# Will this change to a Trainium2 kernel pass its check?

The kernel runs 3 model parts in a row (gptneo, yuan, nllbd) on the 8 cores of one Trainium2 chip. It is written with Tile and Bass and kept as a source tree under src/, which a build step joins into one file. The check builds it, runs it in the instruction-level simulator with the race detector on, and compares the outputs with a reference. The source before the change passes.

## The change

~~~diff
--- a/src/common/vectors.py
+++ b/src/common/vectors.py
@@ -3,6 +3,7 @@
          "nllbd_g_c": (64, 8), "nllbd_b_c": (72, 8), "nllbd_g_m": (80, 8), "nllbd_b_m": (88, 8)}
 BIASES = {"gptneo_b_up": (0, 8), "nllbd_b_up": (8, 4), "nllbd_b_q": (12, 1), "nllbd_b_k": (13, 1), "nllbd_b_v": (14, 1),
           "nllbd_b_cq": (15, 1), "nllbd_b_ck": (16, 1), "nllbd_b_cv": (17, 1)}
+ROWS = {v: at - 8 for v, (at, _) in BIASES.items() if at >= 8}
 EARLY = ("gptneo_g_m", "gptneo_b_m", "gptneo_b_up")
 EARLY_GAINS, EARLY_BIASES = 32, 8
 def place(arena):
--- a/src/nllbd/claim.py
+++ b/src/nllbd/claim.py
@@ -1,4 +1,4 @@
-ON_DVE = ("n_stat", "n_xn", "n_h", "n_q", "n_p", "n_pt", "n_mt", "n_hid", "n_part", "n_ys", "n_out0", "n_out1")
+ON_DVE = ("n_stat", "n_xn", "n_h", "n_q", "n_p", "n_pt", "n_mt", "n_hid", "n_part", "n_ys", "n_out0", "n_out1", "n_t", "n_qkv")
 ON_ACT = ("n_e", "n_xn", "n_h", "n_hid", "n_part")
 def run(k):
     for n in ON_DVE:
--- a/src/nllbd/config.py
+++ b/src/nllbd/config.py
@@ -6,9 +6,9 @@
 TURN_BANKS = (2, 3)
 MEM_BANKS = (4, 5, 6)
 CK_BANK, CV_BANK = 7, 4
-QKV_BANKS = (4, 5, 6)
+PRODUCT_BANK = 6
 SELF_BANK, SELF_TURN, SELF_MIX = 7, 2, 3
-CQ_BANK, CROSS_BANKS, CROSS_TURN, CROSS_MIX = 6, (4, 5), (2, 3), 7
+CROSS_BANKS, CROSS_TURN, CROSS_MIX = (4, 5), (2, 3), 7
 ON_DVE = 5
 WARM_BANK = 7
 UP_BANKS, DOWN_BANKS, SUM_BANK = (4, 5), (6, 7), 4
--- a/src/nllbd/cross.py
+++ b/src/nllbd/cross.py
@@ -1,19 +1,15 @@
-from src.common import soft, warm
-from src.nllbd import mixing
-from src.nllbd.config import CQ_BANK, CROSS_BANKS, CROSS_MIX, CROSS_TURN, MEM_TILES, TILES
-from src.nllbd.self_in import query
-def run(k, tiles, landed):
-    nc, pe, h = k.nc, k.pe, k.sb("n_h")
-    out = k.bank(CQ_BANK)[:, 0:128]
-    pe.wait(landed)
-    for t in range(TILES):
-        pe.wait(tiles[t])
-        m = nc.tensor.matmul(out=out, lhsT=k.sb("n_wcq")[:, t, :], rhs=h[:, t, :], start=t == 0, stop=t == TILES - 1)
-    q = query(k, out, "nllbd_b_cq", pe.mark(m))
-    pe.wait(q)
+from src.common import evac, soft, turn, warm
+from src.nllbd import mixing, raw
+from src.nllbd.config import CROSS_BANKS, CROSS_MIX, CROSS_TURN, MEM_TILES, PRODUCT_BANK, TURN_BANKS
+def run(k, tiles, minus, root):
+    nc, pe, rows = k.nc, k.pe, k.sb("n_qkv")
+    out = k.bank(PRODUCT_BANK)[:, 0:128]
+    pe.wait(raw.applied(k, rows[:, 0:128], out, 384, 128, raw.products(k, tiles, ("cq",), out, None), minus, root))
+    q = turn.blocks(k, TURN_BANKS[0], [rows[:, 0:128]])
+    pe.wait(evac.copy(k, k.dve, k.sb("n_q")[:], k.half(TURN_BANKS[0])[:, 0:128], q))
     s = [k.bank(b)[:, 0:384] for b in CROSS_BANKS]
     ready = [pe.mark(nc.tensor.matmul(out=s[i], lhsT=k.sb("n_q")[:], rhs=k.sb("n_ck")[:, i, :], start=True, stop=True)) for i in range(2)]
-    warm.run(k, CQ_BANK, 10)
+    warm.run(k, PRODUCT_BANK, 10)
     e, p, cv = k.sb("n_e"), k.sb("n_p"), k.sb("n_cv")
     ready = soft.rows(k, s, [e[:, i, :] for i in range(2)], [p[:, i, :] for i in range(2)], k.sb("n_stat")[:, 24:28], ready)
     groups = [([p[:, i, a * 128:a * 128 + 128] for a in range(MEM_TILES)], [cv[:, a, i, :] for a in range(MEM_TILES)]) for i in range(2)]
--- a/src/nllbd/loads.py
+++ b/src/nllbd/loads.py
@@ -13,17 +13,18 @@
 def memory(k, after):
     k.sp.wait(*after)
     _whole(k, "n_mem", "mem", MEM_TILES)
-    _tiled(k, ("ck", "cv"))
+    _tiled(k, ("q", "k", "v", "ck", "cv"))
 def self_weights(k, after):
-    qkv = _tiled(k, ("q", "k", "v"), after)
+    k.sp.wait(*after)
     line = _line(k, "n_bo", "o")
     _whole(k, "n_wo", "w_o", TILES)
-    return qkv, line
+    _tiled(k, ("cq",))
+    return line
 def cross_weights(k, after):
-    q, = _tiled(k, ("cq",), after)
+    k.sp.wait(*after)
     line = _line(k, "n_bco", "co")
     _whole(k, "n_wco", "w_co", TILES)
-    return q, line
+    return line
 def mlp_weights(k, after):
     up = k.stream.load("n_up", k.ins["nllbd_w_up"].rearrange("(p k) n -> p k n", k=TILES), after=after)
     return up, _whole(k, "n_down", "w_down", HIDDEN)
--- a/src/nllbd/memory.py
+++ b/src/nllbd/memory.py
@@ -1,7 +1,7 @@
 from src.common import evac, turn
 from src.common.vectors import bias
 from src.common.kinds import FN, OP
-from src.nllbd.config import CK_BANK, CV_BANK, MEM_BANKS, MEM_TILES, TILES
+from src.nllbd.config import CK_BANK, CV_BANK, MEM_BANKS, MEM_TILES, SCALE, TILES
 def turned(k):
     mem, memt, points = k.sb("n_mem"), k.sb("n_memt"), []
     for a in range(MEM_TILES):
@@ -22,9 +22,10 @@
     p = k.pe.mark(m)
     ck, b = k.sb("n_ck"), bias(k, "nllbd_b_ck")
     k.dve.wait(p)
-    k.dve.mark(nc.vector.tensor_scalar(out=ck[0:64, 0, :], in0=out[0:64], scalar1=b[0:64], scalar2=None, op0=OP.add))
+    k.dve.mark(nc.vector.tensor_scalar(out=ck[0:64, 0, :], in0=out[0:64], scalar1=b[0:64], scalar2=SCALE, op0=OP.add, op1=OP.mult))
     k.act.wait(p)
-    k.act.mark(nc.scalar.activation(out=ck[64:128, 1, :], in_=out[64:128], func=FN.Identity, bias=b[64:128], scale=1.0))
+    k.act.wait(k.act.mark(nc.scalar.mul(out=k.sb("n_bck")[64:128], in_=b[64:128], mul=SCALE)))
+    k.act.mark(nc.scalar.activation(out=ck[64:128, 1, :], in_=out[64:128], func=FN.Identity, bias=k.sb("n_bck")[64:128], scale=SCALE))
     out = k.bank(CV_BANK)[:, 0:384].rearrange("p (a f) -> p a f", a=MEM_TILES)
     for a in range(MEM_TILES):
         for t in range(TILES):
--- a/src/nllbd/plan.py
+++ b/src/nllbd/plan.py
@@ -7,6 +7,7 @@
                ("n_kp", [128, 2, 128], BF), ("n_vp", [128, 2, 128], BF))
     arena.plan("flow", 0, ("n_xn", [128, 1024], BF), ("n_h", [128, 8, 128], BF), ("n_q", [128, 128], BF), ("n_e", [128, 2, 384], F32), ("n_p", [128, 2, 384], BF),
                ("n_pt", [128, 6, 128], BF), ("n_mt", [128, 128], BF), ("n_hid", [128, 4, 128], BF), ("n_part", [128, 8, 128], BF), ("n_ys", [128, 128], BF),
-               ("n_out0", [128, 512], BF), ("n_out1", [128, 512], BF), ("n_y1", [128, 2048], BF), ("n_stat", [128, 32], F32))
+               ("n_out0", [128, 512], BF), ("n_out1", [128, 512], BF), ("n_y1", [128, 2048], BF), ("n_stat", [128, 32], F32), ("n_shift", [128, 16], F32),
+               ("n_gw", [128, 512], F32), ("n_bw", [128, 512], F32), ("n_t", [128, 384], F32), ("n_qkv", [128, 384], BF), ("n_bck", [128, 1], F32))
     arena.plan("mail", 16 * KB, ("mixa", [128, 8, 128], BF), ("mixc", [128, 8, 128], BF), ("parts1", [128, 8, 128], BF), ("y2", [128, 8, 128], BF))
 
--- /dev/null
+++ b/src/nllbd/raw.py
@@ -0,0 +1,64 @@
+from src.common import evac, norm, turn, warm
+from src.common.consts import EPS
+from src.common.kinds import FN, OP
+from src.common.vectors import GAINS, ROWS, gain
+from src.nllbd.config import TILES, TURN_BANKS, WARM_BANK
+from src.nllbd.residual import banks
+HALF = TILES // 2
+def constants(k, which, names, at, bank):
+    nc, pe, n = k.nc, k.pe, 128 * len(names)
+    out = k.bank(bank)
+    for dest, vector in (("n_gw", "nllbd_g_" + which), ("n_bw", "nllbd_b_" + which)):
+        col, _ = GAINS[vector]
+        for j, name in enumerate(names):
+            w, part = k.sb("n_w" + name), out[:, j * 128:j * 128 + 128]
+            for t in range(TILES):
+                v = k.sb("gains_b")[:, col + t:col + t + 1].broadcast_to([128, 128])
+                m = nc.tensor.matmul(out=part, lhsT=v, rhs=w[:, t, :], start=j == t == 0, stop=False, skip_group_check=True)
+            if dest == "n_bw" and name != "v":
+                row = ROWS["nllbd_b_" + name]
+                pick = k.sb("ident")[0:10, row:row + 1].broadcast_to([10, 128])
+                m = nc.tensor.matmul(out=part, lhsT=pick, rhs=k.sb("bias_rows1")[:], start=False, stop=False, skip_group_check=True)
+        p = evac.copy(k, k.dve, k.sb(dest)[:, at:at + n], out[:, 0:n], pe.mark(m))
+        pe.wait(p)
+def shift_by(k, rows, ready):
+    nc, dve, stat = k.nc, k.dve, k.sb("n_shift")
+    for i, piece in enumerate(rows):
+        dve.wait(ready)
+        p = dve.mark(nc.vector.bn_stats(out=stat[:, 4 + 6 * i:10 + 6 * i], in_=piece))
+    dve.wait(p)
+    dve.wait(dve.mark(nc.vector.bn_aggr(out=stat[:, 0:2], in_=stat[:, 4:4 + 6 * len(rows)])))
+    return dve.mark(nc.vector.tensor_scalar(out=stat[:, 2:3], in0=stat[:, 0:1], scalar1=-1.0, scalar2=None, op0=OP.mult))
+def turned(k, which, ready, shifted, warmth):
+    nc, act, dve = k.nc, k.act, k.dve
+    x, xb, h, stat, shift = banks(k), k.sb("n_xn"), k.sb("n_h"), k.sb("n_stat"), k.sb("n_shift")
+    halves = [xb[:, 0:512], xb[:, 512:1024]]
+    dve.wait(ready[0], shifted)
+    first = dve.mark(nc.vector.tensor_scalar(out=halves[0], in0=x[0], scalar1=shift[:, 0:1], scalar2=None, op0=OP.subtract))
+    act.wait(ready[1], shifted)
+    second = act.mark(nc.scalar.activation(out=halves[1], in_=x[1], func=FN.Identity, bias=shift[:, 2:3], scale=1.0))
+    warm.run(k, WARM_BANK, warmth)
+    k.pe.wait(first, second)
+    low = turn.blocks(k, TURN_BANKS[0], [xb[:, t::TILES] for t in range(HALF)])
+    high = turn.blocks(k, TURN_BANKS[1], [xb[:, t::TILES] for t in range(HALF, TILES)])
+    p = norm.moments(k, halves, stat, [first, second])
+    dve.wait(p)
+    minus = dve.mark(nc.vector.tensor_scalar(out=stat[:, 3:4], in0=stat[:, 0:1], scalar1=-1.0, scalar2=None, op0=OP.mult))
+    g = gain(k, "nllbd_g_" + which)
+    tiles = turn.scaled_dve(k, TURN_BANKS[0], h, g[:, 0:HALF], None, low) + turn.scaled_act(k, TURN_BANKS[1], h[:, HALF:TILES, :], g[:, HALF:TILES], None, high)
+    return tiles, minus, norm.inverse_root(k, stat[:, 2:3], stat[:, 1:2], EPS["nllbd"], p)
+def products(k, tiles, names, out, landed):
+    for j, name in enumerate(names):
+        k.pe.wait(landed)
+        for t in range(TILES):
+            k.pe.wait(tiles[t])
+            m = k.nc.tensor.matmul(out=out[:, j * 128:j * 128 + 128], lhsT=k.sb("n_h")[:, t, :], rhs=k.sb("n_w" + name)[:, t, :],
+                                   start=j == t == 0, stop=t == TILES - 1, skip_group_check=True)
+    return k.pe.mark(m)
+def applied(k, out, product, at, n, ready, minus, root):
+    nc, dve, stat, t = k.nc, k.dve, k.sb("n_stat"), k.sb("n_t")[:, 0:n]
+    dve.wait(ready, minus)
+    p = dve.mark(nc.vector.scalar_tensor_tensor(out=t, in0=k.sb("n_gw")[:, at:at + n], scalar=stat[:, 3:4], in1=product, op0=OP.mult, op1=OP.add))
+    dve.wait(p, root)
+    return dve.mark(nc.vector.scalar_tensor_tensor(out=out, in0=t, scalar=stat[:, 2:3], in1=k.sb("n_bw")[:, at:at + n], op0=OP.mult, op1=OP.add))
+
--- a/src/nllbd/self_in.py
+++ b/src/nllbd/self_in.py
@@ -1,30 +1,23 @@
-from src.common.vectors import bias
+from src.common import evac, turn
 from src.common.kinds import FN, OP
-from src.nllbd.config import QKV_BANKS, SCALE, TILES
-def query(k, source, name, ready):
-    k.dve.wait(ready)
-    return k.dve.mark(k.nc.vector.tensor_scalar(out=k.sb("n_q")[:], in0=source, scalar1=bias(k, name), scalar2=SCALE, op0=OP.add, op1=OP.mult))
-def run(k, tiles, landed):
-    nc, pe, act, h = k.nc, k.pe, k.act, k.sb("n_h")
-    banks = [k.bank(b)[:, 0:128] for b in QKV_BANKS]
-    done = []
-    for i, n in enumerate("qkv"):
-        w = k.sb("n_w" + n)
-        pe.wait(landed[i])
-        for t in range(TILES):
-            pe.wait(tiles[t])
-            a, b = (h, w) if n == "v" else (w, h)
-            m = nc.tensor.matmul(out=banks[i], lhsT=a[:, t, :], rhs=b[:, t, :], start=t == 0, stop=t == TILES - 1)
-        done.append(pe.mark(m))
-    q = query(k, banks[0], "nllbd_b_q", done[0])
-    act.wait(done[1])
-    k.dve.wait(done[1])
-    b, kp = bias(k, "nllbd_b_k"), k.sb("n_kp")
-    kp = (act.mark(nc.scalar.activation(out=kp[0:64, 0, :], in_=banks[1][0:64], func=FN.Identity, bias=b[0:64], scale=1.0)),
-          k.dve.mark(nc.vector.tensor_scalar(out=kp[64:128, 1, :], in0=banks[1][64:128], scalar1=b[64:128], scalar2=None, op0=OP.add)))
-    k.dve.wait(done[2])
+from src.nllbd import raw
+from src.nllbd.config import PRODUCT_BANK, SCALE, TURN_BANKS
+NAMES = ("q", "k", "v")
+def run(k, tiles, minus, root):
+    nc, rows, kp, vp = k.nc, k.sb("n_qkv"), k.sb("n_kp"), k.sb("n_vp")
+    out = k.bank(PRODUCT_BANK)[:, 0:384]
+    p = raw.applied(k, rows[:], out, 0, 384, raw.products(k, tiles, NAMES, out, None), minus, root)
+    k.pe.wait(p)
+    q = turn.blocks(k, TURN_BANKS[0], [rows[:, 0:128]])
+    key = turn.blocks(k, TURN_BANKS[1], [rows[:, 128:256]])
+    source = k.half(TURN_BANKS[1])[:, 0:128]
+    k.act.wait(key)
+    k0 = k.act.mark(nc.scalar.activation(out=kp[0:64, 0, :], in_=source[0:64], func=FN.Copy, scale=SCALE))
+    q = evac.copy(k, k.dve, k.sb("n_q")[:], k.half(TURN_BANKS[0])[:, 0:128], q)
+    k.dve.wait(key)
+    k1 = k.dve.mark(nc.vector.tensor_scalar(out=kp[64:128, 1, :], in0=source[64:128], scalar1=SCALE, scalar2=None, op0=OP.mult))
+    k.pool.wait(p)
     for i in range(2):
-        own = slice(i * 64, i * 64 + 64)
-        vp = k.dve.mark(nc.vector.tensor_copy(out=k.sb("n_vp")[:, i, own], in_=banks[2][:, own]))
-    return q, kp, vp
+        v = k.pool.mark(nc.gpsimd.tensor_copy(out=vp[:, i, i * 64:i * 64 + 64], in_=rows[:, 256 + i * 64:320 + i * 64]))
+    return q, (k0, k1), v
 
--- a/src/nllbd/self_mix.py
+++ b/src/nllbd/self_mix.py
@@ -1,6 +1,6 @@
 from src.common import soft, warm
 from src.nllbd import mixing
-from src.nllbd.config import QKV_BANKS, SELF_BANK, SELF_MIX, SELF_TURN
+from src.nllbd.config import PRODUCT_BANK, SELF_BANK, SELF_MIX, SELF_TURN
 def mask(k):
     k.nc.tensor.matmul(out=k.bank(SELF_BANK)[:, 0:256], lhsT=k.sb("ident")[:], rhs=k.sb("mask")[:], start=True, stop=False)
 def run(k, q, kp, vp):
@@ -8,7 +8,7 @@
     k.pe.wait(q, *kp)
     m = k.nc.tensor.matmul(out=s, lhsT=k.sb("n_q")[:], rhs=k.sb("n_kp")[:].rearrange("p h r -> p (h r)"), start=False, stop=True)
     point = k.pe.mark(m)
-    warm.run(k, QKV_BANKS[0], 10)
+    warm.run(k, PRODUCT_BANK, 10)
     pr = [p[:, i, 0:128] for i in range(2)]
     ready = soft.rows(k, [s[:, i * 128:i * 128 + 128] for i in range(2)], [e[:, i, 0:128] for i in range(2)], pr, k.sb("n_stat")[:, 24:28], [point],
                       s.rearrange("p (h r) -> p h r", h=2))
--- a/src/schedule.py
+++ b/src/schedule.py
@@ -3,8 +3,8 @@
 from src.common.kernel import Kernel
 from src.gptneo import down, loads as g_loads, norm as g_norm, plan as g_plan, reduce, up
 from src.gptneo.config import TURN_BANKS
-from src.nllbd.config import CQ_BANK, UP_BANKS, WARM_BANK
-from src.nllbd import claim, cross, finish, loads as n_loads, memory, mlp, plan as n_plan, residual, rows, self_in, self_mix
+from src.nllbd.config import PRODUCT_BANK, UP_BANKS, WARM_BANK
+from src.nllbd import claim, cross, finish, loads as n_loads, memory, mlp, plan as n_plan, raw, residual, rows, self_in, self_mix
 from src.yuan import keys, loads as y_loads, norm as y_norm, out, plan as y_plan, project, rope, scores, soften, values
 from src.yuan.config import AHEAD, CHUNKS, EARLY
 def shards(cols, rows, vec):
@@ -74,26 +74,29 @@
     with k.stage("yuan_out"):
         claim.run(k)
         out.run(k)
+        residual.begin(k)
+        shifted = raw.shift_by(k, [k.sb("y0")[:, c * 512:c * 512 + 512] for c in range(2)], None)
+        raw.constants(k, "a", self_in.NAMES, 0, PRODUCT_BANK)
         memory_turned = memory.turned(k)
-        residual.begin(k)
-        memory.projected(k, memory_turned)
     x.gather(k.arena.peek("y1")[:], k.arena.peek("y_ys")[:])
     with k.stage("nllbd_self"):
         ready = residual.add_first(k)
-        qkv, line = n_loads.self_weights(k, ready[:1])
-        tiles = rows.normed(k, residual.banks(k), "a", ready, 26)
+        line = n_loads.self_weights(k, ready[:1])
         self_mix.mask(k)
-        self_mix.run(k, *self_in.run(k, tiles, qkv))
+        self_mix.run(k, *self_in.run(k, *raw.turned(k, "a", ready, shifted, 10)))
         residual.add_bias(k, "n_bo", line)
-        warm.run(k, WARM_BANK, 36)
     x.gather(k.arena.peek("mixa")[:], k.arena.peek("n_mt")[:])
+    with k.stage("nllbd_memory"):
+        memory.projected(k, memory_turned)
+        raw.constants(k, "c", ("cq",), 384, PRODUCT_BANK)
+        warm.run(k, WARM_BANK, 8)
     with k.stage("nllbd_cross"):
         come, ready = residual.add_projected(k, "mixa", "n_wo")
-        q, line = n_loads.cross_weights(k, (come,))
-        tiles = rows.normed(k, residual.banks(k), "c", ready)
-        cross.run(k, tiles, q)
+        line = n_loads.cross_weights(k, (come,))
+        shifted = raw.shift_by(k, residual.banks(k)[:1], ready[0])
+        cross.run(k, *raw.turned(k, "c", ready, shifted, 8))
         residual.add_bias(k, "n_bco", line)
-        warm.run(k, CQ_BANK, 24)
+        warm.run(k, PRODUCT_BANK, 24)
     nc.sync.dma_start(out=outs[0][:, :], in_=k.arena.peek("y0")[:])
     x.gather(k.arena.peek("mixc")[:], k.arena.peek("n_mt")[:])
     with k.stage("yuan_rows"):
~~~

## Review

The diff retires QKV_BANKS and CQ_BANK for PRODUCT_BANK and writes bank constants into more stages. Which lines of src/nllbd name a PSUM bank, and with which numbers, so that overlaps between constants, memory products and warm matmuls can be judged?

~~~text
$ grep -rnE '_BANKS?\b|_TURN\b|_MIX\b|def bank|def half|k\.bank\(|k\.half\(' src/nllbd
src/nllbd/self_in.py:3:from src.nllbd.config import QKV_BANKS, SCALE, TILES
src/nllbd/self_in.py:9:    banks = [k.bank(b)[:, 0:128] for b in QKV_BANKS]
src/nllbd/mixing.py:11:        points.append(evac.copy(k, k.dve if g == 0 else k.act, out, k.half(turn_banks[g])[:, 0:n * 128], p))
src/nllbd/mixing.py:13:    out, terms = k.bank(mix_bank)[:, 0:128], []
src/nllbd/self_mix.py:3:from src.nllbd.config import QKV_BANKS, SELF_BANK, SELF_MIX, SELF_TURN
src/nllbd/self_mix.py:5:    k.nc.tensor.matmul(out=k.bank(SELF_BANK)[:, 0:256], lhsT=k.sb("ident")[:], rhs=k.sb("mask")[:], start=True, stop=False)
src/nllbd/self_mix.py:7:    s, e, p = k.bank(SELF_BANK)[:, 0:256], k.sb("n_e"), k.sb("n_p")
src/nllbd/self_mix.py:11:    warm.run(k, QKV_BANKS[0], 10)
src/nllbd/self_mix.py:16:    return mixing.run(k, [(pr, values)], ready, [vp], (SELF_TURN,), SELF_MIX, "nllbd_b_v")
src/nllbd/cross.py:3:from src.nllbd.config import CQ_BANK, CROSS_BANKS, CROSS_MIX, CROSS_TURN, MEM_TILES, TILES
src/nllbd/cross.py:7:    out = k.bank(CQ_BANK)[:, 0:128]
src/nllbd/cross.py:14:    s = [k.bank(b)[:, 0:384] for b in CROSS_BANKS]
src/nllbd/cross.py:16:    warm.run(k, CQ_BANK, 10)
src/nllbd/cross.py:20:    return mixing.run(k, groups, ready, [], CROSS_TURN, CROSS_MIX, "nllbd_b_cv")
src/nllbd/config.py:5:ROW_BANKS = (0, 1)
src/nllbd/config.py:6:TURN_BANKS = (2, 3)
src/nllbd/config.py:7:MEM_BANKS = (4, 5, 6)
src/nllbd/config.py:8:CK_BANK, CV_BANK = 7, 4
src/nllbd/config.py:9:QKV_BANKS = (4, 5, 6)
src/nllbd/config.py:10:SELF_BANK, SELF_TURN, SELF_MIX = 7, 2, 3
src/nllbd/config.py:11:CQ_BANK, CROSS_BANKS, CROSS_TURN, CROSS_MIX = 6, (4, 5), (2, 3), 7
src/nllbd/config.py:13:WARM_BANK = 7
src/nllbd/config.py:14:UP_BANKS, DOWN_BANKS, SUM_BANK = (4, 5), (6, 7), 4
src/nllbd/mlp.py:4:from src.nllbd.config import DOWN_BANKS, HIDDEN, TILES, UP_BANKS
src/nllbd/mlp.py:10:        out = k.bank(UP_BANKS[m // 2])[:, m % 2 * 128:m % 2 * 128 + 128]
src/nllbd/mlp.py:17:                source, bj = k.bank(UP_BANKS[m // 2])[:, j % 2 * 128:j % 2 * 128 + 128], b[:, j:j + 1]
src/nllbd/mlp.py:27:    for c, bank in enumerate(DOWN_BANKS):
src/nllbd/mlp.py:30:            i = nc.tensor.matmul(out=k.bank(bank), lhsT=hid[:, m, :], rhs=w[:, m, c * 512:c * 512 + 512], start=m == 0, stop=m == HIDDEN - 1)
src/nllbd/mlp.py:32:        k.ends(evac.copy(k, k.dve if c == 0 else k.act, out, k.bank(bank), k.pe.mark(i)), "n_part")
src/nllbd/rows.py:4:from src.nllbd.config import ON_DVE, TILES, TURN_BANKS, WARM_BANK
src/nllbd/rows.py:9:    warm.run(k, WARM_BANK, warmth)
src/nllbd/rows.py:11:    low = turn.blocks(k, TURN_BANKS[0], [xn[:, t::TILES] for t in range(ON_DVE)])
src/nllbd/rows.py:12:    high = turn.blocks(k, TURN_BANKS[1], [xn[:, t::TILES] for t in range(ON_DVE, TILES)])
src/nllbd/rows.py:13:    warm.run(k, WARM_BANK, 5)
src/nllbd/rows.py:15:    return (turn.scaled_dve(k, TURN_BANKS[0], h, g[:, 0:ON_DVE], b[:, 0:ON_DVE], low)
src/nllbd/rows.py:16:            + turn.scaled_act(k, TURN_BANKS[1], h[:, ON_DVE:TILES, :], g[:, ON_DVE:TILES], b[:, ON_DVE:TILES], high))
src/nllbd/memory.py:4:from src.nllbd.config import CK_BANK, CV_BANK, MEM_BANKS, MEM_TILES, TILES
src/nllbd/memory.py:8:        p = turn.blocks(k, MEM_BANKS[a], [mem[:, a, t::TILES] for t in range(TILES)])
src/nllbd/memory.py:10:        points.append(evac.copy(k, lane, memt[:, :, a * 128:a * 128 + 128], k.half(MEM_BANKS[a]).rearrange("p (t r) -> p t r", t=TILES), p))
src/nllbd/memory.py:19:    out = k.bank(CK_BANK)[:, 0:384]
(46 lines in all)
~~~

The lines put SELF_BANK and WARM_BANK both at bank 7, self_mix.py:5 opens a mask sum there, and the diff runs mask before raw.turned, which warms bank 7. Hazards: mask overwritten; PRODUCT_BANK 6 against MEM_BANKS 6; n_shift, n_t and n_qkv placement; dropped weight waits. What does the definition of warm cover?

~~~text
$ grep -rnE . src/common/warm.py
1:def run(k, bank, n):
2:    for _ in range(n):
3:        m = k.nc.tensor.matmul(out=k.bank(bank)[:, 0:256], lhsT=k.sb("ident")[:], rhs=k.sb("mask")[:], start=True, stop=True, skip_group_check=True)
4:    k.pe.mark(m)
~~~

The imports in self_mix.py and rows.py name turn and warm under src/common, and the diff's order puts mask first. Question: what do k.bank, k.half and stage do in src/common/kernel.py?

~~~text
$ cat -n src/common/kernel.py | sed -n '1,70p'
1	from contextlib import contextmanager
2	from src.common.arena import Arena
3	from src.common.banks import Banks
4	from src.common.lane import Lane
5	from src.common.stream import Stream
6	class Kernel:
7	    def __init__(self, tc, ins, outs, stack):
8	        nc = tc.nc
9	        self.tc, self.nc, self.ins, self.outs = tc, nc, ins, outs
10	        self.arena, self.banks = Arena(nc, stack), Banks(nc)
11	        self.sb, self.bank, self.half = self.arena.__getitem__, self.banks.floats, self.banks.halves
12	        self.pe, self.act = Lane(tc, "pe", nc.tensor), Lane(tc, "act", nc.scalar)
13	        self.dve, self.pool = Lane(tc, "dve", nc.vector), Lane(tc, "pool", nc.gpsimd)
14	        self.sp = Lane(tc, "sp", nc.sync)
15	        self.lanes = [self.pe, self.act, self.dve, self.pool, self.sp]
16	        self.section, self.done = 0, None
17	        self.stream = Stream(self)
18	        self.tables = {"exp": "natural_log_exp_and_others", "gelu": "gelu_apprx_tanh_and_others"}
19	    def lists(self, point, *tensors):
20	        self.done.setdefault((point.sem, point.value), []).extend(t[:] for t in tensors)
21	    def ends(self, point, *names):
22	        self.named.update(names)
23	        self.lists(point, *(self.arena.peek(n) for n in names))
24	    def set_apart(self):
25	        if (self.dve.sem, self.dve.count) in self.done:
26	            self.dve.mark(self.nc.vector.memset(self.sb("pad")[:, 0:1], 0.0))
27	        if (self.act.sem, self.act.count) in self.done:
28	            self.act.mark(self.nc.scalar.copy(out=self.sb("pad")[:, 1:2], in_=self.sb("eps")[:, 0:1]))
29	    def table(self, which):
30	        self.nc.scalar.preload_act_table_set(self.tables[which])
31	    @contextmanager
32	    def stage(self, name):
33	        self.section += 1
34	        self.done, self.named = {}, set()
35	        for lane in self.lanes:
36	            lane.restart(self.section)
37	        self.stream.restart()
38	        self.arena.used.clear()
39	        self.banks.used.clear()
40	        with self.tc.tile_critical(name=name, done=self.done):
41	            yield
42	            self.set_apart()
43	            last = [(lane.sem, lane.count) for lane in self.lanes if lane.count]
44	            used = [self.arena.peek(n) for n in sorted(self.arena.used - self.named)] + [self.banks.banks[i] for i in sorted(self.banks.used)]
45	            for key in last:
46	                self.done.setdefault(key, []).extend(t[:] for t in used)
~~~

warm.py:3 rewrites columns 0 to 255 with the same ident and mask product as the mask step, so values stay equal if group checks permit it; kernel.py:40 opens each stage as a tile_critical section. The diff warms WARM_BANK 7 after memory.projected, whose CK_BANK is 7, and raw.constants, in one stage. Which waits precede that overwrite?

~~~text
$ cat -n src/nllbd/memory.py | sed -n '1,45p'
1	from src.common import evac, turn
2	from src.common.vectors import bias
3	from src.common.kinds import FN, OP
4	from src.nllbd.config import CK_BANK, CV_BANK, MEM_BANKS, MEM_TILES, TILES
5	def turned(k):
6	    mem, memt, points = k.sb("n_mem"), k.sb("n_memt"), []
7	    for a in range(MEM_TILES):
8	        p = turn.blocks(k, MEM_BANKS[a], [mem[:, a, t::TILES] for t in range(TILES)])
9	        lane = k.act if a == 1 else k.dve
10	        points.append(evac.copy(k, lane, memt[:, :, a * 128:a * 128 + 128], k.half(MEM_BANKS[a]).rearrange("p (t r) -> p t r", t=TILES), p))
11	    return points
12	def clear(k):
13	    for n in ("n_ck", "n_cv", "n_kp", "n_vp"):
14	        p = k.pool.mark(k.nc.gpsimd.memset(k.sb(n)[:], 0.0))
15	    return p
16	def projected(k, ready):
17	    nc, memt = k.nc, k.sb("n_memt")
18	    k.pe.wait(*ready)
19	    out = k.bank(CK_BANK)[:, 0:384]
20	    for t in range(TILES):
21	        m = nc.tensor.matmul(out=out, lhsT=k.sb("n_wck")[:, t, :], rhs=memt[:, t, :], start=t == 0, stop=t == TILES - 1)
22	    p = k.pe.mark(m)
23	    ck, b = k.sb("n_ck"), bias(k, "nllbd_b_ck")
24	    k.dve.wait(p)
25	    k.dve.mark(nc.vector.tensor_scalar(out=ck[0:64, 0, :], in0=out[0:64], scalar1=b[0:64], scalar2=None, op0=OP.add))
26	    k.act.wait(p)
27	    k.act.mark(nc.scalar.activation(out=ck[64:128, 1, :], in_=out[64:128], func=FN.Identity, bias=b[64:128], scale=1.0))
28	    out = k.bank(CV_BANK)[:, 0:384].rearrange("p (a f) -> p a f", a=MEM_TILES)
29	    for a in range(MEM_TILES):
30	        for t in range(TILES):
31	            m = nc.tensor.matmul(out=out[:, a, :], lhsT=memt[:, t, a * 128:a * 128 + 128], rhs=k.sb("n_wcv")[:, t, :],
32	                                 start=a == t == 0, stop=t == TILES - 1, skip_group_check=True)
33	    k.dve.wait(k.pe.mark(m))
34	    for i in range(2):
35	        own = slice(i * 64, i * 64 + 64)
36	        k.dve.mark(nc.vector.tensor_copy(out=k.sb("n_cv")[:, :, i, own], in_=out[:, :, own]))
~~~

memory.py:26-27 lets ACT read bank 7 after p, and lines 18-36 hold no PE wait on that ACT mark; the diff's constants waits only a DVE copy before warm. The diff also carries memory_turned and shifted into later stages. What do wait, mark and restart do with counts and semaphores?

~~~text
$ cat -n src/common/lane.py | sed -n '1,60p'
1	from typing import NamedTuple
2	class Point(NamedTuple):
3	    sem: object
4	    value: int
5	    section: int
6	class Lane:
7	    def __init__(self, tc, name, engine):
8	        self.engine, self.sem = engine, tc.alloc_semaphore(name)
9	        self.section, self.count, self.seen = 0, 0, {}
10	    def restart(self, section):
11	        self.section, self.count, self.seen = section, 0, {}
12	    def mark(self, instruction):
13	        instruction.then_inc(self.sem, 1)
14	        self.count += 1
15	        return Point(self.sem, self.count, self.section)
16	    def wait(self, *points):
17	        for p in points:
18	            if p is not None and p.section == self.section and self.seen.get(p.sem.num, 0) < p.value:
19	                self.engine.wait_ge(p.sem, p.value)
20	                self.seen[p.sem.num] = p.value
~~~

The warm step in the diff follows constants, which calls evac.copy, and raw.turned calls turn.blocks and the scaled helpers. Question: what waits do the src/common helpers insert on behalf of PE, and does one of them name ACT?

~~~text
$ grep -rnE 'wait\(|def |mark\(|used|return' src/common
src/common/sums.py:1:def add_parts(k, out, box, n, others):
src/common/sums.py:6:    return k.pe.mark(m)
src/common/soft.py:2:def rows(k, scores, e, out, stat, ready, shared=None):
src/common/soft.py:5:    dve.wait(ready[0])
src/common/soft.py:7:        tops = [dve.mark(nc.vector.tensor_reduce(out=stat[:, 0:2], in_=shared, axis=AX.X, op=OP.max, negate=True))] * 2
src/common/soft.py:9:        dve.wait(ready[i])
src/common/soft.py:10:        tops.append(dve.mark(nc.vector.tensor_reduce(out=stat[:, i:i + 1], in_=scores[i], axis=AX.X, op=OP.max, negate=True)))
src/common/soft.py:12:        act.wait(tops[i])
src/common/soft.py:14:        p = act.mark(nc.scalar.activation(out=e[i], in_=scores[i], func=FN.Exp, bias=stat[:, i:i + 1], scale=1.0, accum_out=total))
src/common/soft.py:15:        dve.wait(p)
src/common/soft.py:16:        dve.wait(dve.mark(nc.vector.reciprocal(out=total, in_=total)))
src/common/soft.py:17:        points.append(dve.mark(nc.vector.tensor_scalar(out=out[i], in0=e[i], scalar1=total, scalar2=None, op0=OP.mult)))
src/common/soft.py:18:    return points
src/common/turn.py:2:def blocks(k, bank, sources):
src/common/turn.py:6:    return k.pe.mark(t)
src/common/turn.py:7:def scaled_dve(k, bank, out, gain, bias, ready):
src/common/turn.py:9:    dve.wait(ready)
src/common/turn.py:11:    return [dve.mark(nc.vector.tensor_scalar(out=out[:, i, :], in0=turned[:, i * 128:i * 128 + 128], scalar1=gain[:, i:i + 1],
src/common/turn.py:13:def scaled_act(k, bank, out, gain, bias, ready):
src/common/turn.py:15:    act.wait(ready)
src/common/turn.py:17:    return [act.mark(nc.scalar.activation(out=out[:, i, :], in_=turned[:, i * 128:i * 128 + 128], scale=gain[:, i:i + 1], **how(i)))
src/common/norm.py:2:def moments(k, pieces, stat, ready):
src/common/norm.py:6:        dve.wait(point)
src/common/norm.py:7:        p = dve.mark(nc.vector.bn_stats(out=raw[:, 6 * i:6 * i + 6], in_=piece))
src/common/norm.py:8:    dve.wait(p)
src/common/norm.py:9:    return dve.mark(nc.vector.bn_aggr(out=stat[:, 0:2], in_=raw))
src/common/norm.py:10:def inverse_root(k, out, value, eps, ready, scale=1.0):
src/common/norm.py:12:    act.wait(ready)
src/common/norm.py:13:    p = act.mark(nc.scalar.activation(out=out, in_=value, func=FN.Ln, bias=k.sb("eps")[:, eps:eps + 1], scale=scale))
src/common/norm.py:14:    act.wait(p)
src/common/norm.py:15:    return act.mark(nc.scalar.activation(out=out, in_=out, func=FN.Exp, scale=-0.5))
src/common/norm.py:16:def centred(k, out, x, stat, ready):
src/common/norm.py:17:    k.dve.wait(ready)
src/common/norm.py:18:    return k.dve.mark(k.nc.vector.tensor_scalar(out=out, in0=x, scalar1=stat[:, 0:1], scalar2=stat[:, 2:3], op0=OP.subtract, op1=OP.mult))
src/common/norm.py:19:def centred_halves(k, outs, pieces, stat, ready, eps):
src/common/norm.py:22:    dve.wait(ready)
src/common/norm.py:23:    minus = dve.mark(nc.vector.tensor_scalar(out=stat[:, 3:4], in0=stat[:, 0:1], scalar1=-1.0, scalar2=None, op0=OP.mult))
src/common/norm.py:25:    act.wait(root, minus)
src/common/norm.py:26:    act.wait(act.mark(nc.scalar.activation(out=stat[:, 3:4], in_=stat[:, 3:4], func=FN.Copy, scale=stat[:, 2:3])))
src/common/norm.py:27:    return first, act.mark(nc.scalar.activation(out=outs[1], in_=pieces[1], func=FN.Identity, bias=stat[:, 3:4], scale=stat[:, 2:3]))
(139 lines in all)
~~~

lane.py:18-20 skips None, points of other sections and values already waited for, and emits one wait for each remaining point, with no transitive addition; the printed part of the src/common list showed no PE wait on ACT, but it broke off before evac.copy. The diff also adds tiles to the flow plan and reads y0 in yuan_out. What does the whole schedule order around those stages?

~~~text
$ cat -n src/schedule.py | sed -n '26,103p'
26	        ident = consts.make(k)
27	        late = vectors.load_late(k)
28	        k.table("exp")
29	        spread = vectors.spread_early(k, small, ident, TURN_BANKS[1])
30	        h = g_norm.run(k, landed, spread, ident)
31	        k.table("gelu")
32	        hid, up_read = up.run(k, h, ups)
33	        key_loads = [y_loads.cache(k, "k", c, (up_read,)) for c in range(AHEAD)]
34	        y_loads.weights(k)
35	        k.table("exp")
36	        vectors.spread_late(k, late, TURN_BANKS[0])
37	        down.run(k, hid, downs)
38	    x.swap_rows(k.arena.peek("parts0")[:], k.arena.peek("g_part")[:])
39	    free, turned = {}, []
40	    with k.stage("yuan_keys"):
41	        landed = key_loads + [y_loads.cache(k, "k", c, ()) for c in range(AHEAD, CHUNKS)]
42	        for c in range(EARLY):
43	            turned.append(keys.turn_chunk(k, c, landed[c], free))
44	    with k.stage("gptneo_sum"):
45	        reduce.run(k)
46	    x.gather_rows(k.arena.peek("y0")[:], k.arena.peek("g_ys")[:])
47	    with k.stage("yuan"):
48	        for c in range(EARLY, AHEAD):
49	            turned.append(keys.turn_chunk(k, c, landed[c], free))
50	        warm.run(k, WARM_BANK, 48)
51	        tiles, root = y_norm.run(k)
52	        qk, v, projected = project.run(k, tiles, root)
53	        turned.append(keys.turn_chunk(k, AHEAD, landed[AHEAD], free))
54	        qt, new = rope.run(k, qk)
55	        k.pool.wait(projected)
56	        memory.clear(k)
57	        emptied, kept = [], []
58	        for c in range(CHUNKS):
59	            if len(turned) < CHUNKS:
60	                turned.append(keys.turn_chunk(k, len(turned), landed[len(turned)], free))
61	            scored = scores.chunk(k, c, turned[c][0], qt, emptied, kept)
62	        landed = [y_loads.cache(k, "v", c, (turned[c][1],)) for c in range(CHUNKS)]
63	        normed, diag = soften.rows(k, kept[-1], new)
64	        weights = soften.columns(k, normed)
65	        values.begin(k, v, diag)
66	        for c in range(CHUNKS):
67	            mixed = values.chunk(k, c, landed[c], weights)
68	            if c % values.HALF == values.HALF - 1:
69	                values.finish(k, c // values.HALF, mixed)
70	        y_loads.out_weights(k, mixed)
71	        n_loads.memory(k, (projected, scored, kept[-1]))
72	        warm.run(k, WARM_BANK, 44)
73	    x.gather(k.arena.peek("mix")[:], k.arena.peek("y_mt")[:].rearrange("e h t -> e (h t)"))
74	    with k.stage("yuan_out"):
75	        claim.run(k)
76	        out.run(k)
77	        memory_turned = memory.turned(k)
78	        residual.begin(k)
79	        memory.projected(k, memory_turned)
80	    x.gather(k.arena.peek("y1")[:], k.arena.peek("y_ys")[:])
81	    with k.stage("nllbd_self"):
82	        ready = residual.add_first(k)
83	        qkv, line = n_loads.self_weights(k, ready[:1])
84	        tiles = rows.normed(k, residual.banks(k), "a", ready, 26)
85	        self_mix.mask(k)
86	        self_mix.run(k, *self_in.run(k, tiles, qkv))
87	        residual.add_bias(k, "n_bo", line)
88	        warm.run(k, WARM_BANK, 36)
89	    x.gather(k.arena.peek("mixa")[:], k.arena.peek("n_mt")[:])
90	    with k.stage("nllbd_cross"):
91	        come, ready = residual.add_projected(k, "mixa", "n_wo")
92	        q, line = n_loads.cross_weights(k, (come,))
93	        tiles = rows.normed(k, residual.banks(k), "c", ready)
94	        cross.run(k, tiles, q)
95	        residual.add_bias(k, "n_bco", line)
96	        warm.run(k, CQ_BANK, 24)
97	    nc.sync.dma_start(out=outs[0][:, :], in_=k.arena.peek("y0")[:])
98	    x.gather(k.arena.peek("mixc")[:], k.arena.peek("n_mt")[:])
99	    with k.stage("yuan_rows"):
100	        finish.yuan(k)
101	    with k.stage("nllbd_mlp"):
102	        come, ready = residual.add_projected(k, "mixc", "n_wco")
103	        w_up, w_down = n_loads.mlp_weights(k, (come,))
~~~

Still from the diff's constants: does evac.copy, whose file the earlier list did not reach, wait on anything but the given point?

~~~text
$ grep -rnE . src/common/evac.py
1:def copy(k, lane, out, source, ready):
2:    lane.wait(ready)
3:    return lane.mark(k.nc.vector.tensor_copy(out=out, in_=source) if lane is k.dve else k.nc.scalar.copy(out=out, in_=source))
~~~

The diff adds six tiles to the flow plan and loads q, k and v earlier, and mail starts at 16 KB in the hunk. Question: how does src/common/arena.py place regions, and what size is flow?

~~~text
$ grep -rnE . src/common/arena.py
1:from concourse import mybir
2:from src.common.kinds import BF, F32
3:KB = 1024
4:REGIONS = {
5:    "flow": 64 * KB,
6:    "keys": 64 * KB,
7:    "near": 32 * KB,
8:    "mail": 24 * KB,
9:    "work": 16 * KB,
10:    "fixed": 7 * KB,
11:}
12:WIDTH = {BF: 2, F32: 4}
13:class Arena:
14:    def __init__(self, nc, stack):
15:        hold = stack.enter_context(nc.sbuf_tensor("arena", [128, sum(REGIONS.values())], mybir.dt.uint8))
16:        self.nc, self.start, self.tensors, self.used = nc, {}, {}, set()
17:        at = nc.lookup_mloc(hold).addr
18:        assert at % 32 == 0
19:        for region, size in REGIONS.items():
20:            self.start[region], at = at, at + size
21:    def plan(self, region, at, *rows):
22:        for name, shape, dtype in rows:
23:            size = WIDTH[dtype]
24:            for n in shape[1:]:
25:                size *= n
26:            size = -(-size // 32) * 32
27:            assert at + size <= REGIONS[region], f"{name} ends at {at + size} of {region}"
28:            self.tensors[name] = self.nc.alloc_sbuf_tensor_at(name, shape, dtype, offset=self.start[region] + at)
29:            at += size
30:    def peek(self, name):
31:        return self.tensors[name]
32:    def __getitem__(self, name):
33:        self.used.add(name)
34:        return self.tensors[name]
~~~

evac.py:1-3 waits on its given point only, so constants gives PE no ACT order. schedule.py:75-79 shows claim and out.run in the stage that now also writes n_shift, n_gw and n_bw; arena.py:5 gives flow 64 KB. Which tiles do the plan lines of src/ place at those flow offsets, and where lie n_wq, n_wk and n_wv?

~~~text
$ grep -rnE 'arena\.plan|^ +\("[a-z0-9_]+", \[|_BANKS? *=|OUT_?BANKS?|^[A-Z_, ]*BANK[A-Z_, ]* =' src
src/gptneo/config.py:5:TURN_BANKS = (2, 3)
src/gptneo/config.py:6:UP_BANKS = (0, 1)
src/gptneo/config.py:7:DOWN_BANKS = (4, 5, 6, 7)
src/gptneo/config.py:8:SUM_BANKS = (4, 5, 6, 7)
src/gptneo/plan.py:3:    arena.plan("flow", 0, ("g_up", [128, 16, 1024], BF), ("g_down", [128, 8, 2048], BF))
src/gptneo/plan.py:4:    arena.plan("work", 0, ("g_x", [128, 2048], BF), ("g_xn", [128, 2048], BF), ("g_h", [128, 16, 128], BF))
src/gptneo/plan.py:5:    arena.plan("work", 12 * 1024, ("g_stat", [128, 28], F32))
src/gptneo/plan.py:6:    arena.plan("work", 4 * 1024, ("g_part", [128, 2048], BF), ("g_hid", [128, 8, 128], BF))
src/gptneo/plan.py:7:    arena.plan("work", 12 * 1024, ("g_ys", [16, 2048], BF))
src/gptneo/plan.py:8:    arena.plan("mail", 0, ("parts0", [128, 2048], BF), ("y0", [128, 2048], BF))
src/nllbd/config.py:5:ROW_BANKS = (0, 1)
src/nllbd/config.py:6:TURN_BANKS = (2, 3)
src/nllbd/config.py:7:MEM_BANKS = (4, 5, 6)
src/nllbd/config.py:8:CK_BANK, CV_BANK = 7, 4
src/nllbd/config.py:9:QKV_BANKS = (4, 5, 6)
src/nllbd/config.py:10:SELF_BANK, SELF_TURN, SELF_MIX = 7, 2, 3
src/nllbd/config.py:11:CQ_BANK, CROSS_BANKS, CROSS_TURN, CROSS_MIX = 6, (4, 5), (2, 3), 7
src/nllbd/config.py:13:WARM_BANK = 7
src/nllbd/config.py:14:UP_BANKS, DOWN_BANKS, SUM_BANK = (4, 5), (6, 7), 4
src/nllbd/plan.py:4:    arena.plan("keys", 0, *((f"n_w{n}", [128, 8, 128], BF) for n in ("q", "k", "v", "cq", "ck", "cv")), ("n_wo", [128, 8, 1024], BF),
src/nllbd/plan.py:5:               ("n_wco", [128, 8, 1024], BF), ("n_up", [128, 8, 512], BF), ("n_down", [128, 4, 1024], BF), ("n_bo", [1, 1024], BF), ("n_bco", [1, 1024], BF))
src/nllbd/plan.py:6:    arena.plan("near", 0, ("n_mem", [128, 3, 1024], BF), ("n_memt", [128, 8, 384], BF), ("n_ck", [128, 2, 384], BF), ("n_cv", [128, 3, 2, 128], BF),
src/nllbd/plan.py:7:               ("n_kp", [128, 2, 128], BF), ("n_vp", [128, 2, 128], BF))
src/nllbd/plan.py:8:    arena.plan("flow", 0, ("n_xn", [128, 1024], BF), ("n_h", [128, 8, 128], BF), ("n_q", [128, 128], BF), ("n_e", [128, 2, 384], F32), ("n_p", [128, 2, 384], BF),
src/nllbd/plan.py:9:               ("n_pt", [128, 6, 128], BF), ("n_mt", [128, 128], BF), ("n_hid", [128, 4, 128], BF), ("n_part", [128, 8, 128], BF), ("n_ys", [128, 128], BF),
src/nllbd/plan.py:10:               ("n_out0", [128, 512], BF), ("n_out1", [128, 512], BF), ("n_y1", [128, 2048], BF), ("n_stat", [128, 32], F32))
src/nllbd/plan.py:11:    arena.plan("mail", 16 * KB, ("mixa", [128, 8, 128], BF), ("mixc", [128, 8, 128], BF), ("parts1", [128, 8, 128], BF), ("y2", [128, 8, 128], BF))
src/common/consts.py:6:    arena.plan("fixed", 0, ("ident_f", [128, 128], F32), ("ident", [128, 128], BF), ("eighth", [128, 128], BF), ("fold_f", [128, 2 * SPAN], F32), ("fold", [128, 2 * SPAN], BF), ("blocks", [128, RUN], F32),
src/common/consts.py:7:               ("mask", [128, 256], BF), ("ones", [1, 128], BF), ("slots_f", [128, 16], F32), ("slots", [128, 16], BF), ("eps", [128, 2], F32), ("pad", [128, 2], F32))
src/common/vectors.py:9:    arena.plan("fixed", 2336, ("gains_b", [128, 96], BF), ("gains", [128, 96], F32), ("bias_rows0", [8, 128], BF), ("bias_rows1", [10, 128], BF),
src/common/vectors.py:10:               ("biases", [128, 18], F32), ("turn_row", [1, 128], BF), ("turn", [128, 128], F32), ("g_bd", [4, 512], BF), ("n_bd", [1, 128], BF))
src/yuan/config.py:11:KEY_BANKS = (0, 1, 2, 3)
src/yuan/config.py:12:TURN_BANKS = (6, 7)
src/yuan/config.py:13:QK_BANK, V_BANK, Q_BANK = 4, 5, 6
src/yuan/config.py:14:SCORE_BANKS = (4, 5)
src/yuan/config.py:15:FOLD_BANK, BACK_BANKS = 6, (7, 4)
src/yuan/config.py:16:MIX_BANKS = (0, 1)
src/yuan/config.py:17:OUT_BANK = 2
src/yuan/plan.py:5:    arena.plan("flow", 0, *((f"y_kv{c}", [128, BLOCKS, 128], BF) for c in range(CHUNKS)))
src/yuan/plan.py:6:    arena.plan("keys", 0, ("y_kt", [128, CHUNKS * BLOCKS, 128], BF))
(54 lines in all)
~~~

The diff puts constants after out.run within yuan_out. Question: which banks and tiles does src/yuan/out.py use?

~~~text
$ grep -rnE . src/yuan/out.py
1:from src.common import evac
2:from src.yuan.config import OUT_BANK
3:def run(k):
4:    nc, mix, wo, out = k.nc, k.sb("mix"), k.sb("y_wo"), k.bank(OUT_BANK)[:, 0:256]
5:    for j in range(16):
6:        m = nc.tensor.matmul(out=out, lhsT=mix[:, j // 2, j % 2 * 128:j % 2 * 128 + 128], rhs=wo[:, j, :], start=j == 0, stop=j == 15)
7:    k.ends(evac.copy(k, k.dve, k.sb("y_ys")[:], out, k.pe.mark(m)), "y_ys")
~~~

lane.py:18 emits waits by section and the ACT read of bank 7 in memory.py:27 has no PE wait found so far. Question: do the pages say how the race detector orders engines, whether PSUM counts, and how an open sum treats skip_group_check?

~~~text
$ grep -rnE '[Rr]ace detect|race.*PSUM|PSUM.*race|skip_group_check|vector clock|happens.before' docs
(library or docs, not printed)
~~~

evac.py:1-3 waits on the given point only, and out.run uses OUT_BANK, which is 2 in src/yuan/config.py:17. The page 02-psum.md says that the race detector reports accesses of two engines to one PSUM bank and quadrant when nothing orders them, and that skip_group_check=True exempts a matmul from the group check. What does the check of the changed kernel report?

## Verdict

1. The change moves memory.projected into a stage nllbd_memory and follows it there with raw.constants and warm.run on WARM_BANK.
2. config.py:8 and 13 give CK_BANK 7 and WARM_BANK 7. memory.py:26-27 lets ACT read out[64:128] of bank 7; warm.py:3 lets PE write columns 0 to 255 of that bank with start=True.
3. Before, schedule.py:79 ended its stage with projected, and the bank 7 warm of rows.py:9 came in a later stage; kernel.py:43-46 lists used banks at each stage end, which likely ordered the two.
4. Now both lie in one stage. constants makes PE wait on DVE copies (evac.py:1-3). DVE's program order covers the DVE read at memory.py:25. The DVE waits at memory.py:24 and 33 and in constants are on PE points, so no wait read leads from ACT's mark to PE; lane.py:16-20 adds none.
5. The mask now precedes a bank 7 warm, but warm.py:3 writes the same product, so the values agree. Group treatment there stays open and is likely harmless with the check skipped.
6. Memory: the plan.py:8-10 tiles end at 20352 and the diff's six add 6496 bytes, below 64 KB (arena.py:5). The order of n_gw after y_kv stays open, likely held by stage tracking.
7. Weighing most: PE overwrites bank 7 unordered with ACT's read, likely a reported race.

Forecast: data race.

## The check

~~~text
tile_stack_gptneo_yuan_nllbd.py: 49 modules, 1175 lines
E   concourse.bass_interp.WorkerRaceCondition: Worker process crashed during simulation: 1 (exit code 1), 2 (exit code 1), 3 (exit code 1), 4 (exit code 1), 5 (exit code 1), 6 (exit code 1), 7 (exit code 1), 8 (exit code 1)
E   Worker 1 raised bass_rust.PsumBankConflict: PSUM bank conflict (core 0): PE WRITE(bank7) and the earlier Activation READ(bank7) both use PSUM bank 7, partitions 64-95, and nothing orders them: the earlier instruction is Activation instruction #80 and engine PE is only synchronized with Activation instructions through #78. Two engines may not access one 2048-byte PSUM bank within the same 32-partition quadrant at the same time, reads included and whether or not their bytes overlap (here partitions 64-127 on Activation and 0-127 on PE): the bank is one single-ported RAM per partition and the hardware does not arbitrate. On trn2 the NEFF runs to completion and NRT reports TRAINIUM_NC_ERROR_TYPE_PSUM_COLLISION (NRT_EXEC_COMPLETED_WITH_ERR, code 1004), a colliding read can return corrupted data and a colliding Activation or DVE write is mostly dropped; measured for every pairing of a PE write, an Activation read or write and a DVE read or write in one block, clean across quadrants and across banks. Order the two with a semaphore wait, or put them on different banks. (neuron-cc's sched
E   Prior Instruction I-2333 : ACT Activation wait:S[DMAHOSTGEN0_88]>=32 out=[dt.bfloat16@timed_kernel/n_ck_178_set+49536:[[768, 64], [1, 384]]] in=[dt.float32@bank7_set+32768:[[512, 64], [1, 384]], dt.float32@timed_kernel/n_bck_201_set+64:[[1, 64], [1, 1]], 0.125, 0] func=ActivationFunctionType.Identity  update:S[act]++1 layer=timed_kernel
E   Current Instruction I-2384 :  PE Matmult wait:S[dve]>=148 out=[dt.float32@bank7_set:[[512, 128], [1, 256]]] in=[dt.bfloat16@timed_kernel/mask_102_set:[[256, 128], [1, 256]], dt.bfloat16@timed_kernel/ident_97_set:[[128, 128], [1, 128]]] start_tensor_calc=True stop_tensor_calc=True tile_size=(128, 128) tile_position=(0, 0)  layer=timed_kernel
E   Prior READ AP: PhysicalAccessPattern(ap=[[512, 64], [1, 384]], offset=32768, dtype=dt.float32, dynamic_ap_info=None, memref='bank7', memsetref='bank7_set', shape_register=None, bass_ap=None)
E   Current WRITE AP: PhysicalAccessPattern(ap=[[512, 128], [1, 256]], offset=0, dtype=dt.float32, dynamic_ap_info=None, memref='bank7', memsetref='bank7_set', shape_register=None, bass_ap=None)
E   Prior Instruction Traceback:
E     File "test_sim_stack_gptneo_yuan_nllbd.py", line 1161, in test_tile_stack_gptneo_yuan_nllbd
E       _rtest()
E     File "test_sim_stack_gptneo_yuan_nllbd.py", line 867, in test_tile_stack_gptneo_yuan_nllbd
E       _ret = tile_stack_gptneo_yuan_nllbd_kernel(tc, ins, outs)
E     File "src/main.py:9, in tile_stack_gptneo_yuan_nllbd_kernel
E       schedule__run(tc, ins, outs, stack)
E     File "src/schedule.py:90, in schedule__run
E       nllbd_memory__projected(k, memory_turned)
E     File "src/nllbd/memory.py:28, in nllbd_memory__projected
E       k.act.mark(nc.scalar.activation(out=ck[64:128, 1, :], in_=out[64:128], func=common_kinds__FN.Identity, bias=k.sb("n_bck")[64:128], scale=nllbd_config__SCALE))
E   Current Instruction Traceback:
E     File "test_sim_stack_gptneo_yuan_nllbd.py", line 1161, in test_tile_stack_gptneo_yuan_nllbd
E       _rtest()
E     File "test_sim_stack_gptneo_yuan_nllbd.py", line 867, in test_tile_stack_gptneo_yuan_nllbd
E       _ret = tile_stack_gptneo_yuan_nllbd_kernel(tc, ins, outs)
E     File "src/main.py:9, in tile_stack_gptneo_yuan_nllbd_kernel
E       schedule__run(tc, ins, outs, stack)
E     File "src/schedule.py:92, in schedule__run
E       common_warm__run(k, nllbd_config__WARM_BANK, 8)
E     File "src/common/warm.py:3, in common_warm__run
E       m = k.nc.tensor.matmul(out=k.bank(bank)[:, 0:256], lhsT=k.sb("ident")[:], rhs=k.sb("mask")[:], start=True, stop=True, skip_group_check=True)
E   (The other workers' errors are in this exception's `raised`, and on stderr.)
1 failed
~~~

## Finding the cause

The check answered with PsumBankConflict on bank 7 between the ACT read in projected and the PE warm at schedule.py:92. The message names a semaphore wait or different banks as ways out. In the changed file, which lines surround that warm, and does constants end on PRODUCT_BANK right before it?

~~~text
$ cat -n src/schedule.py | sed -n '74,104p'
74	    with k.stage("yuan_out"):
75	        claim.run(k)
76	        out.run(k)
77	        residual.begin(k)
78	        shifted = raw.shift_by(k, [k.sb("y0")[:, c * 512:c * 512 + 512] for c in range(2)], None)
79	        raw.constants(k, "a", self_in.NAMES, 0, PRODUCT_BANK)
80	        memory_turned = memory.turned(k)
81	    x.gather(k.arena.peek("y1")[:], k.arena.peek("y_ys")[:])
82	    with k.stage("nllbd_self"):
83	        ready = residual.add_first(k)
84	        line = n_loads.self_weights(k, ready[:1])
85	        self_mix.mask(k)
86	        self_mix.run(k, *self_in.run(k, *raw.turned(k, "a", ready, shifted, 10)))
87	        residual.add_bias(k, "n_bo", line)
88	    x.gather(k.arena.peek("mixa")[:], k.arena.peek("n_mt")[:])
89	    with k.stage("nllbd_memory"):
90	        memory.projected(k, memory_turned)
91	        raw.constants(k, "c", ("cq",), 384, PRODUCT_BANK)
92	        warm.run(k, WARM_BANK, 8)
93	    with k.stage("nllbd_cross"):
94	        come, ready = residual.add_projected(k, "mixa", "n_wo")
95	        line = n_loads.cross_weights(k, (come,))
96	        shifted = raw.shift_by(k, residual.banks(k)[:1], ready[0])
97	        cross.run(k, *raw.turned(k, "c", ready, shifted, 8))
98	        residual.add_bias(k, "n_bco", line)
99	        warm.run(k, PRODUCT_BANK, 24)
100	    nc.sync.dma_start(out=outs[0][:, :], in_=k.arena.peek("y0")[:])
101	    x.gather(k.arena.peek("mixc")[:], k.arena.peek("n_mt")[:])
102	    with k.stage("yuan_rows"):
103	        finish.yuan(k)
104	    with k.stage("nllbd_mlp"):
~~~

The traceback names constants' neighbour, warm at schedule.py:92, as the writer. If that warm moved to PRODUCT_BANK, the last reader of bank 6 would be the copy in constants. Does constants make PE wait on that copy before it returns?

~~~text
$ cat -n src/nllbd/raw.py | sed -n '8,23p'
8	def constants(k, which, names, at, bank):
9	    nc, pe, n = k.nc, k.pe, 128 * len(names)
10	    out = k.bank(bank)
11	    for dest, vector in (("n_gw", "nllbd_g_" + which), ("n_bw", "nllbd_b_" + which)):
12	        col, _ = GAINS[vector]
13	        for j, name in enumerate(names):
14	            w, part = k.sb("n_w" + name), out[:, j * 128:j * 128 + 128]
15	            for t in range(TILES):
16	                v = k.sb("gains_b")[:, col + t:col + t + 1].broadcast_to([128, 128])
17	                m = nc.tensor.matmul(out=part, lhsT=v, rhs=w[:, t, :], start=j == t == 0, stop=False, skip_group_check=True)
18	            if dest == "n_bw" and name != "v":
19	                row = ROWS["nllbd_b_" + name]
20	                pick = k.sb("ident")[0:10, row:row + 1].broadcast_to([10, 128])
21	                m = nc.tensor.matmul(out=part, lhsT=pick, rhs=k.sb("bias_rows1")[:], start=False, stop=False, skip_group_check=True)
22	        p = evac.copy(k, k.dve, k.sb(dest)[:, at:at + n], out[:, 0:n], pe.mark(m))
23	        pe.wait(p)
~~~

raw.py:22-23 shows that constants ends with PE waiting on the DVE copy out of its bank, and schedule.py:91 passes PRODUCT_BANK, so bank 6 is free when line 92 starts. Does warming that bank instead of WARM_BANK clear the PSUM conflict, and does the rest of the changed kernel then agree with the reference?

PsumBankConflict names a PE write of bank 7 against an earlier ACT read of bank 7, partitions 64-95, with PE synchronized to ACT only through #78 and the read being #80. The read is memory.py:28, the activation that fills ck[64:128, 1, :] from CK_BANK 7 and carries act's increment. The write is warm.py:3, reached from schedule.py:92. Between them raw.constants gives PE only waits on DVE copies (raw.py:22-23, seen in the message as S[dve]>=148), and DVE is not made to wait for that ACT increment. The change set it off by placing warm.run(k, WARM_BANK, 8) behind memory.projected in the single stage nllbd_memory, with no Lane wait there leading from that ACT read to PE.

~~~diff
--- a/src/schedule.py
+++ b/src/schedule.py
@@ -89,7 +89,7 @@
     with k.stage("nllbd_memory"):
         memory.projected(k, memory_turned)
         raw.constants(k, "c", ("cq",), 384, PRODUCT_BANK)
-        warm.run(k, WARM_BANK, 8)
+        warm.run(k, PRODUCT_BANK, 8)
     with k.stage("nllbd_cross"):
         come, ready = residual.add_projected(k, "mixa", "n_wo")
         line = n_loads.cross_weights(k, (come,))
~~~

The conflict on bank 7 should disappear, because the eight warm matmuls write bank 6, whose last reader is the DVE copy that PE already waited for at raw.py:23. The check likely passes; the later stages, not reached by the failed run, are the remaining risk.

~~~text
tile_stack_gptneo_yuan_nllbd.py: 49 modules, 1175 lines
Relative error of output 0 in the simulator: 2.825e-03
Relative error of output 1 in the simulator: 4.173e-03
Relative error of output 2 in the simulator: 6.424e-03
1 passed
~~~

## Why

In stage nllbd_memory, memory.projected lets ACT read bank 7 (CK_BANK) at memory.py:28 to fill n_ck[64:128, 1, :]. The warm-up at schedule.py:92 then let PE write bank 7 (WARM_BANK). Between them, raw.constants made PE wait only for DVE copies (raw.py:22-23); the message has PE synchronized with ACT only through #78, while the read was #80. The changed kernel stopped with PsumBankConflict on that pair. With only line 92 moved to PRODUCT_BANK, bank 6, the check passed; no run kept bank 7 and added a PE wait on ACT.

In these runs, a bank 7 warm-up failed in the same stage as projected with no PE wait on its ACT read; the passing versions had the next bank 7 warm-up after projected in a later stage.

Read before the verdict: src/common/kernel.py:1-70, src/nllbd/memory.py:1-45, src/common/lane.py:1-60, src/schedule.py:26-103.
